# Will this change to a Trainium2 kernel pass its check?

The kernel runs 3 model parts in a row (mamba780, stable3, mt5d) on the 8 cores of one Trainium2 chip. It is written with Tile and Bass and kept as a source tree under src/, which a build step joins into one file. The check builds it, runs it in the instruction-level simulator with the race detector on, and compares the outputs with a reference. The source before the change passes.

## The change

~~~diff
--- a/src/common/consts.py
+++ b/src/common/consts.py
@@ -5,12 +5,12 @@
         nc, fixed = k.nc, k.fixed
         self.ident_f = fixed.tile("ident_f", [P, P], F4)
         self.ident = fixed.tile("ident", [P, P], BF)
-        self.ones_f = fixed.tile("ones_f", [P, P], F4)
         self.ones = fixed.tile("ones", [P, P], BF)
         nc.gpsimd.memset(self.ident_f[:], 0.0)
         select(nc, self.ident_f[:], OP.not_equal, 1.0, 1, -1)
         nc.vector.tensor_copy(self.ident[:], self.ident_f[:])
-        nc.vector.memset(self.ones_f[:], 1.0)
+        self.zero = fixed.tile("zero", [P, 512], BF)
+        nc.vector.memset(self.zero[:], 0.0)
         nc.vector.memset(self.ones[:], 1.0)
 def select(nc, tile, keep, fill, per_row, per_col, base=0):
     nc.gpsimd.affine_select(out=tile, in_=tile, compare_op=keep, fill=fill, base=base,
--- a/src/common/pe.py
+++ b/src/common/pe.py
@@ -1,8 +1,13 @@
+from src.common.types import F4
 def chain(nc, out, pairs, first=True, last=True):
     pairs = list(pairs)
     for i, (lhsT, rhs) in enumerate(pairs):
         ins = nc.tensor.matmul(out, lhsT=lhsT, rhs=rhs, start=first and i == 0, stop=last and i == len(pairs) - 1)
     return ins
+def warm(k, n):
+    ps = k.bank(4, "warm_ps", [128, 512], F4)
+    for _ in range(n):
+        k.nc.tensor.matmul(ps[:], lhsT=k.consts.ident[:], rhs=k.consts.zero[:], start=True, stop=True)
 def flip(k, out, in_):
     rows = in_.shape[0]
     return k.nc.tensor.transpose(out, in_, k.consts.ident[0:rows, 0:rows])
--- a/src/mamba780/conv.py
+++ b/src/mamba780/conv.py
@@ -13,5 +13,5 @@
 def gate(k, m):
     silu2(k, m.zS[:], m.z[:], m.zth[:])
     for i in range(NCH):
-        k.nc.gpsimd.tensor_scalar(m.zG[:, i, :], m.zS[:, i, :], m.g_o_col[:, i : i + 1], None, OP.mult)
+        k.nc.vector.tensor_scalar(m.zG[:, i, :], m.zS[:, i, :], m.g_o_col[:, i : i + 1], None, OP.mult)
 
--- a/src/mamba780/load.py
+++ b/src/mamba780/load.py
@@ -13,15 +13,15 @@
     load(m.w_z[:], ins["mamba780_w_z"].rearrange("(p j) n -> p j n", j=KT))
     load(m.w_o[:], ins["mamba780_w_o"].rearrange("(c p) n -> p c n", p=P))
 def load_small(k, m):
-    act, ins, w = k.nc.scalar, k.ins, m.work
+    act, pool, ins, w = k.nc.scalar, k.nc.gpsimd, k.ins, m.work
     m.g_a = w.tile("g_a", [P, KT], BF)
     act.dma_start(out=m.g_a[:], in_=ins["mamba780_g_a"].rearrange("(p j) -> p j", j=KT))
-    m.dt_bias = row_to_all(k, w, "dt_bias", ins["mamba780_dt_bias"], BF, queue=act)
-    m.a_log = row_to_all(k, w, "a_log", ins["mamba780_a_log"], BF, queue=act)
     m.taps = w.tile("taps", [TAPS, NU * P], BF)
     act.dma_start(out=m.taps[:, OWN:], in_=ins["mamba780_taps"][:, WIDE:])
     act.dma_start(out=m.taps[:, 0:OWN], in_=ins["mamba780_taps"][:, bass.ds(k.pid * OWN, OWN)])
+    m.g_o = w.tile("g_o", [NCH, P], BF)
+    act.dma_start(out=m.g_o[:], in_=ins["mamba780_g_o"].rearrange("(c p) -> c p", p=P))
+    m.a_log = row_to_all(k, w, "a_log", ins["mamba780_a_log"], BF)
+    m.dt_bias = row_to_all(k, w, "dt_bias", ins["mamba780_dt_bias"], BF)
     m.skip = row_to_all(k, w, "skip", ins["mamba780_skip"], BF)
-    m.g_o = w.tile("g_o", [NCH, P], BF)
-    k.nc.gpsimd.dma_start(out=m.g_o[:], in_=ins["mamba780_g_o"].rearrange("(c p) -> c p", p=P))
 
--- a/src/mamba780/norm.py
+++ b/src/mamba780/norm.py
@@ -4,6 +4,8 @@
 from src.mamba780.config import D, EPS, KT, T
 def norm(k, m):
     nc, w = k.nc, m.work
+    m.g_f = w.tile("g_f", [P, KT], F4)
+    nc.vector.tensor_copy(m.g_f[:], m.g_a[:])
     half = D // 2
     parts = w.tile("x_parts", [T, 2], F4)
     junk = m.h
@@ -19,6 +21,11 @@
         ps = k.bank((0, 6, 7)[g], f"hT_ps{g}", [P, 4, T], BF)
         for i in range(4):
             flip(k, ps[:, i, :], rows[:, 4 * g + i, :])
-        gain = m.g_a[:, 4 * g : 4 * g + 4].unsqueeze(2).to_broadcast([P, 4, T])
-        nc.vector.tensor_tensor(m.hT[:, 4 * g : 4 * g + 4, :], ps[:], gain, OP.mult)
+        if g == 1:
+            for i in range(4):
+                j = 4 * g + i
+                nc.scalar.activation(m.hT[:, j, :], ps[:, i, :], FN.Copy, scale=m.g_f[:, j : j + 1])
+        else:
+            gain = m.g_a[:, 4 * g : 4 * g + 4].unsqueeze(2).to_broadcast([P, 4, T])
+            nc.vector.tensor_tensor(m.hT[:, 4 * g : 4 * g + 4, :], ps[:], gain, OP.mult)
 
--- a/src/mamba780/small.py
+++ b/src/mamba780/small.py
@@ -10,16 +10,15 @@
     m.cols = m.work.tile("cols", [P, NU * TAPS + NCH], F4)
     nc.vector.tensor_copy(m.cols[:], ps[:, 0 : NU * TAPS + NCH])
     m.g_o_col = m.cols[:, NU * TAPS :]
-def diagonals(k, m):
-    pool, w = k.nc.gpsimd, m.work
-    for i in (3, 4, 0, 1, 2):
-        part = slice(i * TAPS, (i + 1) * TAPS)
-        wide = [P, TAPS, P]
-        pool.tensor_tensor(m.diag[:, part, :], k.consts.ident[:].unsqueeze(1).to_broadcast(wide),
-                           m.cols[:, part].unsqueeze(2).to_broadcast(wide), OP.mult)
-    half = w.tile("skip_half", [P, OWN_HEADS], F4)
-    pool.tensor_scalar(half[:], m.skip[:], 0.5, None, OP.mult)
+def diagonals(k, m, blocks):
+    for i in blocks:
+        for j in range(i * TAPS, (i + 1) * TAPS):
+            k.nc.vector.tensor_scalar(m.diag[:, j, :], k.consts.ident[:], m.cols[:, j : j + 1], None, OP.mult)
+def diagonal_skip(k, m):
+    nc = k.nc
+    half = m.work.tile("skip_half", [P, OWN_HEADS], F4)
+    nc.vector.tensor_scalar(half[:], m.skip[:], 0.5, None, OP.mult)
     for h in range(OWN_HEADS):
         part = slice((h % 2) * HE, (h % 2 + 1) * HE)
-        pool.tensor_scalar(m.diag_skip[:, h // 2, part], k.consts.ident[:, part], half[:, h : h + 1], None, OP.mult)
+        nc.vector.tensor_scalar(m.diag_skip[:, h // 2, part], k.consts.ident[:, part], half[:, h : h + 1], None, OP.mult)
 
--- a/src/schedule.py
+++ b/src/schedule.py
@@ -1,5 +1,6 @@
 from src.common.consts import Consts
 from src.common.exchange import Exchange
+from src.common.pe import warm
 from src.common.tables import LOGS, TANH, switch
 from src.common.types import BF, CORES, ENG, F4, P
 from src.mamba780 import config as mc
@@ -36,36 +37,39 @@
     m_load.load_x(k, m)
     m_load.load_small(k, m)
     m_load.load_weights(k, m)
-    s_load.load_weights(k, s, 0)
+    for i in range(3):
+        s_load.load_weights(k, s, i)
     k.consts = Consts(k)
     decay.triangles(k, m)
     s_load.load_small(k, s)
     fold.gains(k, s)
     mamba(k, m, x)
     fold.bias(k, s, 0)
+    warm(k, 6)
     fold.fold(k, s, 0)
-    k.stream.hold(out.out(k, m, x.got["mix"], x.mine["y0"]))
-    s_load.load_weights(k, s, 1)
+    out.out(k, m, x.got["mix"], x.mine["y0"])
     y0 = x.gather("y0")
+    warm(k, 12)
     s_plan.plan_cache(k, s)
     s_plan.plan_vals(k, s, 5)
-    fold.bias(k, s, 1)
-    fold.fold(k, s, 1)
     stable(k, s, x, y0)
     decoder(k, s, x)
     x.finish()
 def mamba(k, m, x):
+    warm(k, 9)
     norm.norm(k, m)
     project.project_dt(k, m)
     small.columns(k, m)
-    small.diagonals(k, m)
+    project.project_u(k, m, (3, 4), 1, k.nc.scalar.copy)
+    k.nc.vector.memset(m.uT[:, :, 0 : mc.TAPS - 1], 0.0)
     decay.steps(k, m)
-    k.nc.vector.memset(m.uT[:, :, 0 : mc.TAPS - 1], 0.0)
-    project.project_u(k, m, (3, 4), 1, k.nc.scalar.copy)
+    small.diagonals(k, m, (3, 4))
     decay.fade(k, m)
     conv.conv(k, m, (3, 4), 3)
+    small.diagonals(k, m, (0, 1, 2))
+    small.diagonal_skip(k, m)
+    project.project_u(k, m, (0, 1, 2), 2, k.nc.vector.tensor_copy)
     mix.link(k, m)
-    project.project_u(k, m, (0, 1, 2), 2, k.nc.vector.tensor_copy)
     project.project_z(k, m, (0,))
     conv.conv(k, m, (0, 1, 2), 4)
     project.project_z(k, m, (1, 2))
@@ -79,25 +83,27 @@
     soft.masks(k, s)
     scores.prepare(k, s)
     k.stream.hold(s_norm.norm(k, s, y0))
-    s_load.load_weights(k, s, 2)
     s_load.load_keys(k, s)
     s_load.load_vals(k, s, 0)
     s_norm.rows(k, s, y0)
     s_project.project(k, s, 0)
     s_project.rotate(k, s, 0)
-    s_project.project(k, s, 1)
     scores.queries(k, s)
-    fold.bias(k, s, 2)
-    fold.fold(k, s, 2)
-    s_project.rotate(k, s, 1)
-    s_project.new_scores(k, s)
-    keys.turn_keys(k, s, range(0, scores.PER))
-    s_project.project(k, s, 2)
     s_plan.plan_late(k, s)
-    for g in range(scores.BANKS):
-        if g:
-            keys.turn_keys(k, s, range(g * scores.PER, (g + 1) * scores.PER), (6, 7, 3, 4))
-        scores.scores(k, s, g)
+    for c in range(sc.B // sc.KEY_CHUNK):
+        pairs = range(c * keys.PER, (c + 1) * keys.PER)
+        keys.turn_keys(k, s, pairs, (6, 7, 3, 4))
+        for i in pairs:
+            scores.scores(k, s, i)
+        if c in (0, 2):
+            i = 1 + c // 2
+            fold.bias(k, s, i)
+            fold.fold(k, s, i)
+        if c in (1, 3):
+            s_project.project(k, s, 1 + c // 2)
+        if c == 4:
+            s_project.rotate(k, s, 1)
+            s_project.new_scores(k, s)
     s_plan.plan_vals(k, s, 3)
     s_load.load_vals(k, s, 5)
     s_load.load_out(k, s, "a")
@@ -117,8 +123,10 @@
     d_plan.plan_work(k, d)
     attend.mask(k, d)
     d_load.gain_columns(k, d)
+    warm(k, 12)
     s_out.out_a(k, s, heads, x.mine["y1a"])
     y1 = x.gather("y1a")
+    warm(k, 8)
     d_load.fold(k, d, 0, (d.w_q, d.w_k, d.w_v))
     x0 = y1[:, 0 : dc.NK, :]
     attend.self_attend(k, d, x0, x.mine["self"])
@@ -130,10 +138,12 @@
     memory.values(k, d)
     attend.cross_attend(k, d, x1, x1b, x.mine["cross"])
     mixed = x.gather("cross")
+    warm(k, 10)
     d_load.fold(k, d, 2, (d.w_gate, d.w_up))
     x2, x2b = attend.project_back(k, d, "c", mixed, d.w_co, x1)
     ffn.hidden(k, d, x2, x2b, x.mine["hidden"], lambda: switch(k, TANH))
     every = x.gather("hidden")
+    warm(k, 8)
     s_out.out_r(k, s, heads, x.mine["y1r"])
     s_out.rows_a(k, d.work, y1)
     ffn.down(k, d, every, x.mine["y2"])
--- a/src/stable3/plan.py
+++ b/src/stable3/plan.py
@@ -17,7 +17,6 @@
     s.xT = early.tile("s_xT", [P, NA + NB, B], BF)
     s.qkv = k.fixed.tile("s_qkv", [B, 3, OWN_HEADS, E], F4)
     s.q_pad = early.tile("q_pad", [B, OWN_HEADS, PAD + E + PAD], BF)
-    s.zero = early.tile("zero_q", [P, 512], BF)
     return s
 def plan_cache(k, s):
     keys, s.val_frame = k.arena.frame("keys"), k.arena.frame("vals")
--- a/src/stable3/scores.py
+++ b/src/stable3/scores.py
@@ -8,7 +8,6 @@
     return [(c, u, PAD + P * c - E * u) for c in range(BLOCKS) for u in range(UNITS) if E * u < P * (c + 1) and E * (u + 1) > P * c]
 def prepare(k, s):
     k.nc.gpsimd.memset(s.q_pad[:], 0.0)
-    k.nc.gpsimd.memset(s.zero[:], 0.0)
 def queries(k, s):
     nc = k.nc
     nc.vector.tensor_copy(s.q_pad[:, :, PAD : PAD + E], s.qkv[:, 0, :, :])
@@ -19,20 +18,20 @@
         for h in range(OWN_HEADS):
             flip(k, ps[:, h, :, :].rearrange("p a b -> p (a b)"), s.q_pad[:, h, at : at + P])
         (nc.vector.tensor_copy if i % 2 else nc.scalar.copy)(s.q[:, i, :, :], ps[:, :, :, u // SLO])
-def scores(k, s, g):
+def scores(k, s, i):
     nc = k.nc
-    todo = windows()
-    ps = k.bank((5, 0, 1)[g], f"s_ps{g}", [P, PER, UNITS * OWN_HEADS], F4)
-    nc.tensor.matmul(ps[:].rearrange("p a c -> p (a c)"), lhsT=k.consts.ident[:], rhs=s.zero[:], start=True, stop=False)
-    for j in range(PER):
-        i = g * PER + j
-        kT = turned(s, i)
-        for c in range(BLOCKS):
-            mine = [n for n, t in enumerate(todo) if t[0] == c]
-            u0, n = todo[mine[0]][1], len(mine)
-            nc.tensor.matmul(ps[:, j, u0 * OWN_HEADS : (u0 + n) * OWN_HEADS], lhsT=kT[:, c, :],
-                             rhs=s.q[:, mine[0] : mine[0] + n, :, i], start=False, stop=j == PER - 1 and c == BLOCKS - 1)
-    (nc.scalar.copy if g == 1 else nc.vector.tensor_copy)(s.s_sb[:, g * PER : (g + 1) * PER, :], ps[:])
+    g, j = divmod(i, PER)
+    if j == 0:
+        s.s_ps = k.bank((5, 0, 1)[g], f"s_ps{g}", [P, PER, UNITS * OWN_HEADS], F4)
+        nc.tensor.matmul(s.s_ps[:].rearrange("p a c -> p (a c)"), lhsT=k.consts.ident[:], rhs=k.consts.zero[:], start=True, stop=False)
+    todo, kT = windows(), turned(s, i)
+    for c in range(BLOCKS):
+        mine = [n for n, t in enumerate(todo) if t[0] == c]
+        u0, n = todo[mine[0]][1], len(mine)
+        nc.tensor.matmul(s.s_ps[:, j, u0 * OWN_HEADS : (u0 + n) * OWN_HEADS], lhsT=kT[:, c, :],
+                         rhs=s.q[:, mine[0] : mine[0] + n, :, i], start=False, stop=j == PER - 1 and c == BLOCKS - 1)
+    if j == PER - 1:
+        (nc.scalar.copy if g == 1 else nc.vector.tensor_copy)(s.s_sb[:, g * PER : (g + 1) * PER, :], s.s_ps[:])
 def by_sequence(k, s):
     s.t = []
     cols = s.s_sb[:].rearrange("p a (x l h) -> p (a x) l h", l=SLO, h=OWN_HEADS)
~~~

## Review

The diff moves loads, folds and score banks in src/schedule.py, and drops a hold around out.out. From that hunk: in what order do loads, frames and plans stand from the first line to the decoder, and which holds are there?

~~~text
$ cat -n src/schedule.py | sed -n '14,92p'
14	from src.stable3 import fold, keys, scores, soft, values
15	from src.stable3 import load as s_load
16	from src.stable3 import norm as s_norm
17	from src.stable3 import out as s_out
18	from src.stable3 import plan as s_plan
19	from src.stable3 import project as s_project
20	MESSAGES = {
21	    "mix": ((mc.T, CORES, mc.MIX), F4, True),
22	    "y0": ((mc.T, mc.MSG), F4, False),
23	    "heads": ((sc.E, sc.OWN_HEADS, sc.B), BF, False),
24	    "y1a": ((P, sc.B), BF, False),
25	    "y1r": ((sc.B, sc.COLS_R), BF, False),
26	    "self": ((P, dc.B), BF, False),
27	    "cross": ((P, dc.B), BF, False),
28	    "hidden": ((P, dc.NH * dc.B), BF, False),
29	    "y2": ((dc.B, P), BF, False),
30	}
31	def run(k, stack):
32	    k.x = x = Exchange(k, stack, MESSAGES)
33	    stack.enter_context(k.tc.manual_schedule(engines={ENG.PE, ENG.DVE, ENG.Activation, ENG.SP}))
34	    m, s = m_plan(k), s_plan.plan(k)
35	    switch(k, LOGS)
36	    m_load.load_x(k, m)
37	    m_load.load_small(k, m)
38	    m_load.load_weights(k, m)
39	    s_load.load_weights(k, s, 0)
40	    k.consts = Consts(k)
41	    decay.triangles(k, m)
42	    s_load.load_small(k, s)
43	    fold.gains(k, s)
44	    mamba(k, m, x)
45	    fold.bias(k, s, 0)
46	    fold.fold(k, s, 0)
47	    k.stream.hold(out.out(k, m, x.got["mix"], x.mine["y0"]))
48	    s_load.load_weights(k, s, 1)
49	    y0 = x.gather("y0")
50	    s_plan.plan_cache(k, s)
51	    s_plan.plan_vals(k, s, 5)
52	    fold.bias(k, s, 1)
53	    fold.fold(k, s, 1)
54	    stable(k, s, x, y0)
55	    decoder(k, s, x)
56	    x.finish()
57	def mamba(k, m, x):
58	    norm.norm(k, m)
59	    project.project_dt(k, m)
60	    small.columns(k, m)
61	    small.diagonals(k, m)
62	    decay.steps(k, m)
63	    k.nc.vector.memset(m.uT[:, :, 0 : mc.TAPS - 1], 0.0)
64	    project.project_u(k, m, (3, 4), 1, k.nc.scalar.copy)
65	    decay.fade(k, m)
66	    conv.conv(k, m, (3, 4), 3)
67	    mix.link(k, m)
68	    project.project_u(k, m, (0, 1, 2), 2, k.nc.vector.tensor_copy)
69	    project.project_z(k, m, (0,))
70	    conv.conv(k, m, (0, 1, 2), 4)
71	    project.project_z(k, m, (1, 2))
72	    conv.gate(k, m)
73	    mix.values(k, m)
74	    switch(k, LOGS)
75	    mix.mix(k, m, x.mine["mix"])
76	    x.trade("mix")
77	def stable(k, s, x, y0):
78	    s_norm.weights(k, s)
79	    soft.masks(k, s)
80	    scores.prepare(k, s)
81	    k.stream.hold(s_norm.norm(k, s, y0))
82	    s_load.load_weights(k, s, 2)
83	    s_load.load_keys(k, s)
84	    s_load.load_vals(k, s, 0)
85	    s_norm.rows(k, s, y0)
86	    s_project.project(k, s, 0)
87	    s_project.rotate(k, s, 0)
88	    s_project.project(k, s, 1)
89	    scores.queries(k, s)
90	    fold.bias(k, s, 2)
91	    fold.fold(k, s, 2)
92	    s_project.rotate(k, s, 1)
~~~

Line 48 loads weights 1 behind the hold of line 47, line 82 loads weights 2 behind the hold of line 81, and line 50 calls plan_cache. The diff puts all three weight loads at line 39. From the src/stable3/plan.py hunk: which frames hold the weight tiles, and where do plan_cache, plan_vals and plan_late place theirs?

~~~text
$ cat -n src/stable3/plan.py | sed -n '1,60p'
1	from src.common.types import BF, F4, P
2	from src.mamba780.config import T
3	from src.stable3.config import B, COLS_A, COLS_R, D, E, G, HEADS, KEY_CHUNK, NA, NB, OWN, OWN_HEADS, PAD, PAIRS, SLO, TWO, UNITS, VAL_CHUNK, VLO
4	EARLY = 44_416
5	class Stable:
6	    pass
7	def plan(k):
8	    s = Stable()
9	    proj, early = k.arena.frame("proj"), k.arena.frame("vals", skip=EARLY)
10	    s.work = early
11	    s.wA = proj.tile("wA", [P, 3, NA, OWN], BF)
12	    s.wB = proj.tile("wB", [P, 3, NB, OWN], BF)
13	    s.wC = proj.tile("wC", [P, 3, NA, OWN], BF)
14	    s.bw = k.fixed.tile("s_bw", [B, 3, OWN], F4)
15	    s.x = k.fixed.tile("s_x", [T, D], BF)
16	    s.xn = early.tile("s_xn", [T, D - 1024], BF)
17	    s.xT = early.tile("s_xT", [P, NA + NB, B], BF)
18	    s.qkv = k.fixed.tile("s_qkv", [B, 3, OWN_HEADS, E], F4)
19	    s.q_pad = early.tile("q_pad", [B, OWN_HEADS, PAD + E + PAD], BF)
20	    s.zero = early.tile("zero_q", [P, 512], BF)
21	    return s
22	def plan_cache(k, s):
23	    keys, s.val_frame = k.arena.frame("keys"), k.arena.frame("vals")
24	    s.keys = [keys.tile(f"keys{i}", [P, KEY_CHUNK * SLO * E], BF) for i in range(B // KEY_CHUNK)]
25	    s.vals = []
26	def plan_vals(k, s, n):
27	    for i in range(len(s.vals), len(s.vals) + n):
28	        pad = 64 if i == G // VAL_CHUNK - 1 else 0
29	        s.vals.append(s.val_frame.tile(f"vals{i}", [P, VAL_CHUNK * VLO * E + pad], BF))
30	def plan_late(k, s):
31	    late = k.arena.frame("proj")
32	    s.late, s.tail = late, k.arena.frame("keys", skip=57 * 1024)
33	    s.s_sb = late.tile("s_sb", [P, PAIRS, UNITS * OWN_HEADS], F4)
34	    s.p = late.tile("p_diag", [P, TWO * OWN_HEADS, VLO, G], BF)
35	    s.w_o = k.arena.frame("proj", skip=17920).tile("s_w_o", [E, HEADS, COLS_A + COLS_R], BF)
~~~

Lines 11-13 put wA, wB and wC in frame "proj"; lines 31-35 place s_sb and p_diag there again from the start, and s_w_o at 17920. The diff runs folds and projections of blocks 1 and 2 after plan_late. From k.arena in those lines: where are frames, skips and stream holds implemented, and where is each used?

~~~text
$ grep -rnE 'class Arena|class Frame|class Stream|def hold|def frame|def bank|arena\.frame|arena =|\.hold\(|def tile\(|def load\(|\.consts\b.*=|self\.fixed|ones_f|\bs\.zero|k\.consts\.zero' src
src/stable3/values.py:16:    even_odd = k.consts.ident[0:B, 0:B].rearrange("b (g a) -> b g a", a=TWO)
src/stable3/plan.py:9:    proj, early = k.arena.frame("proj"), k.arena.frame("vals", skip=EARLY)
src/stable3/plan.py:20:    s.zero = early.tile("zero_q", [P, 512], BF)
src/stable3/plan.py:23:    keys, s.val_frame = k.arena.frame("keys"), k.arena.frame("vals")
src/stable3/plan.py:31:    late = k.arena.frame("proj")
src/stable3/plan.py:32:    s.late, s.tail = late, k.arena.frame("keys", skip=57 * 1024)
src/stable3/plan.py:35:    s.w_o = k.arena.frame("proj", skip=17920).tile("s_w_o", [E, HEADS, COLS_A + COLS_R], BF)
src/stable3/scores.py:11:    k.nc.gpsimd.memset(s.zero[:], 0.0)
src/stable3/scores.py:26:    nc.tensor.matmul(ps[:].rearrange("p a c -> p (a c)"), lhsT=k.consts.ident[:], rhs=s.zero[:], start=True, stop=False)
src/stable3/out.py:10:    nc.tensor.matmul(ps[:], lhsT=s.x[:, bass.ds(k.pid * COLS_A, COLS_A)], rhs=k.consts.ident[:, FIRST:], start=True, stop=False)
src/stable3/out.py:16:    nc.tensor.matmul(ps[:], lhsT=k.consts.ident[:, FIRST:], rhs=s.x[:, bass.ds(k.pid * COLS_R + START_R, COLS_R)], start=True, stop=False)
src/mamba780/decay.py:46:        nc.tensor.matmul(ps[:], lhsT=k.consts.ident[:], rhs=m.mask[:].unsqueeze(1).to_broadcast(wide), start=True, stop=False)
src/mamba780/plan.py:7:    f, b = k.arena.frame("keys"), k.arena.frame("vals")
src/schedule.py:40:    k.consts = Consts(k)
src/schedule.py:47:    k.stream.hold(out.out(k, m, x.got["mix"], x.mine["y0"]))
src/schedule.py:81:    k.stream.hold(s_norm.norm(k, s, y0))
src/common/kern.py:6:        self.arena = Arena(tc, stack)
src/common/kern.py:9:        self.fixed = self.arena.frame("fixed")
src/common/kern.py:10:    def bank(self, number, name, shape, dtype):
src/common/arena.py:9:class Frame:
src/common/arena.py:14:    def tile(self, name, shape, dtype):
src/common/arena.py:19:class Arena:
src/common/arena.py:23:    def frame(self, region, skip=0):
src/common/arena.py:25:    def bank(self, number, name, shape, dtype):
src/common/stream.py:3:class Stream:
src/common/stream.py:6:    def load(self, dst, src):
src/common/stream.py:12:    def hold(self, ins):
src/common/consts.py:8:        self.ones_f = fixed.tile("ones_f", [P, P], F4)
src/common/consts.py:13:        nc.vector.memset(self.ones_f[:], 1.0)
src/common/exchange.py:5:        inbox, outbox = k.arena.frame("inbox"), k.fixed
src/mt5d/plan.py:8:    f = k.arena.frame("keys")
src/mt5d/plan.py:18:    d.work = k.arena.frame("vals")
src/mt5d/plan.py:19:    d.memT = k.arena.frame("proj").tile("d_memT", [P, NK, MEM], BF)
src/mt5d/ffn.py:33:    nc.tensor.matmul(yps[:], lhsT=d.own[:], rhs=k.consts.ident_f[:], start=True, stop=False)
src/build.py:158:def load(name):
~~~

The grep put Frame at src/common/arena.py:9, Arena at :19 and Stream at src/common/stream.py:3; ones_f is set and used just in consts.py lines 8 and 13. From src/common/arena.py:23: what region starts and sizes apply, and are frames of one region addressed from one base?

~~~text
$ cat -n src/common/arena.py | sed -n '1,50p'
1	from math import prod
2	from src.common.types import SIZE
3	KB = 1024
4	BANK = 2 * KB
5	SIZES = {"keys": 60 * KB, "vals": 60 * KB + 128, "proj": 37 * KB + 512, "inbox": 28 * KB, "fixed": 22 * KB}
6	LIMIT = 212_800
7	REGIONS = {name: sum(list(SIZES.values())[:i]) for i, name in enumerate(SIZES)}
8	assert sum(SIZES.values()) <= LIMIT
9	class Frame:
10	    def __init__(self, arena, region, skip=0):
11	        self.arena, self.region = arena, region
12	        self.base, self.size = REGIONS[region], SIZES[region]
13	        self.top = skip
14	    def tile(self, name, shape, dtype):
15	        at = self.top
16	        self.top += -(-prod(shape[1:]) * SIZE[dtype] // 32) * 32
17	        assert self.top <= self.size, f"region {self.region}: {name} ends at {self.top} of {self.size}"
18	        return self.arena.sbuf.tile(shape, dtype, name=name, offset=self.base + at)
19	class Arena:
20	    def __init__(self, tc, stack):
21	        self.sbuf = stack.enter_context(tc.sbuf_pool(name="arena", bufs=1))
22	        self.psum = stack.enter_context(tc.psum_pool(name="banks", bufs=1))
23	    def frame(self, region, skip=0):
24	        return Frame(self, region, skip)
25	    def bank(self, number, name, shape, dtype):
26	        return self.psum.tile(shape, dtype, name=name, offset=number * BANK)
~~~

The frame grep pointed to arena.py and stream.py for placement and holds, and the diff calls bias, fold, project, rotate and new_scores later. Searching from those names: which lines of src/stable3 read or write wA, wB, wC, s_sb, p_diag, the late frame and s_w_o?

~~~text
$ grep -rnE 'wA|wB|wC|s_sb|s\.p\b|s\.p\[|s\.late|s\.tail|s\.w_o|s\.work|s\.xT|k\.stream|k\.bank' src/stable3
src/stable3/soft.py:6:    nc, w = k.nc, s.late
src/stable3/soft.py:28:    ps = k.bank(3, "p_ps", [P, VLO, G, TWO], BF)
src/stable3/soft.py:34:    pT = s.tail.tile("pT", [P, TWO, VLO, G], BF)
src/stable3/soft.py:37:        nc.vector.tensor_scalar(s.p[:, n, :, :], pT[:, n // OWN_HEADS, :, :], s.p_mask[:, n : n + 1], None, OP.mult)
src/stable3/norm.py:12:    nc, w = k.nc, s.work
src/stable3/norm.py:28:        ps = k.bank((0, 5, 0)[g], f"s_xT_ps{g}", [P, 4, T], BF)
src/stable3/norm.py:31:        (nc.scalar.copy if g == 1 else nc.vector.tensor_copy)(s.xT[:, 4 * g : 4 * g + 4, :], ps[:, :, FIRST:])
src/stable3/values.py:4:    s.v_new = s.tail.tile("v_new", [B, OWN_HEADS, P], BF)
src/stable3/values.py:15:    ps = k.bank(4, "mix_ps_s", [P, G, TWO, OWN_HEADS], F4)
src/stable3/values.py:23:            nc.tensor.matmul(ps[0 : w.shape[1], g, :, :], lhsT=w, rhs=s.p[:, :, sl, g], start=False, stop=g == G - 1 and sl == VLO - 1)
src/stable3/project.py:6:    ps = k.bank(1 + i % 2, f"qkv_ps{i}", [B, OWN], F4)
src/stable3/project.py:7:    chain(k.nc, ps[:], ((s.xT[:, c, :], wt) for c, wt in enumerate(blocks(s, i))))
src/stable3/project.py:10:    nc, w = k.nc, s.work
src/stable3/project.py:21:    nc, w = k.nc, s.work
src/stable3/plan.py:10:    s.work = early
src/stable3/plan.py:11:    s.wA = proj.tile("wA", [P, 3, NA, OWN], BF)
src/stable3/plan.py:12:    s.wB = proj.tile("wB", [P, 3, NB, OWN], BF)
src/stable3/plan.py:13:    s.wC = proj.tile("wC", [P, 3, NA, OWN], BF)
src/stable3/plan.py:17:    s.xT = early.tile("s_xT", [P, NA + NB, B], BF)
src/stable3/plan.py:32:    s.late, s.tail = late, k.arena.frame("keys", skip=57 * 1024)
src/stable3/plan.py:33:    s.s_sb = late.tile("s_sb", [P, PAIRS, UNITS * OWN_HEADS], F4)
src/stable3/plan.py:34:    s.p = late.tile("p_diag", [P, TWO * OWN_HEADS, VLO, G], BF)
src/stable3/plan.py:35:    s.w_o = k.arena.frame("proj", skip=17920).tile("s_w_o", [E, HEADS, COLS_A + COLS_R], BF)
src/stable3/fold.py:5:    return [s.wA[:, i, j, :] for j in range(NA)] + [s.wB[:, i, j, :] for j in range(NB)]
src/stable3/fold.py:7:    ps = k.bank(3 + i % 2, f"s_bw_ps{i}", [B, OWN], F4)
src/stable3/fold.py:8:    every = blocks(s, i) + [s.wC[:, i, j, :] for j in range(NA)]
src/stable3/fold.py:20:            nc.vector.scalar_tensor_tensor(w, s.wC[:, i, c, :], gain[:, at : at + 1], w, OP.mult, OP.add)
src/stable3/scores.py:16:    s.q = s.work.tile("q_win", [P, len(todo), OWN_HEADS, PAIRS], BF)
src/stable3/scores.py:18:        ps = k.bank(3 + i % 2, f"q_ps{i}", [P, OWN_HEADS, PAIRS, 2], BF)
src/stable3/scores.py:25:    ps = k.bank((5, 0, 1)[g], f"s_ps{g}", [P, PER, UNITS * OWN_HEADS], F4)
src/stable3/scores.py:35:    (nc.scalar.copy if g == 1 else nc.vector.tensor_copy)(s.s_sb[:, g * PER : (g + 1) * PER, :], ps[:])
src/stable3/scores.py:38:    cols = s.s_sb[:].rearrange("p a (x l h) -> p (a x) l h", l=SLO, h=OWN_HEADS)
src/stable3/scores.py:40:        ps = k.bank((2, 3, 4, 6)[h], f"t_ps{h}", [B, SLO, P], F4)
src/stable3/load.py:20:    k.stream.load(s.wA[:, i, :, :], w[0:START_B, :].rearrange("(p s) n -> p s n", s=NA))
src/stable3/load.py:21:    k.stream.load(s.wB[:, i, :, :], w[START_B:START_C, :].rearrange("(p s) n -> p s n", s=NB))
src/stable3/load.py:22:    k.stream.load(s.wC[:, i, :, :], w[START_C:D, :].rearrange("(p s) n -> p s n", s=NA))
src/stable3/load.py:27:        k.stream.load(t[:].rearrange("p (b n) -> p b n", b=KEY_CHUNK), src[:, b : b + KEY_CHUNK, :])
src/stable3/load.py:32:        k.stream.load(t[:, 0 : VAL_CHUNK * VLO * E].rearrange("p (g n) -> p g n", g=VAL_CHUNK), src[:, g : g + VAL_CHUNK, :])
src/stable3/load.py:36:    k.stream.load(s.w_o[:, :, at : at + n], w[:, :, bass.ds(first, n)])
src/stable3/out.py:9:    ps = k.bank(1, "y1_a_ps", [COLS_A, B], F4)
(45 lines in all)
~~~

The diff keeps calls to fold.gains, fold.bias and fold.fold from the schedule but moves blocks 1 and 2 late into the key loop. From the name fold.fold: which tiles, bank numbers and engines does a fold read and write, and do its outputs lie in the weight tiles?

~~~text
$ cat -n src/stable3/fold.py | sed -n '1,50p'
1	from src.common.pe import chain
2	from src.common.types import F4, FN, OP, P
3	from src.stable3.config import B, NA, NB, OWN
4	def blocks(s, i):
5	    return [s.wA[:, i, j, :] for j in range(NA)] + [s.wB[:, i, j, :] for j in range(NB)]
6	def bias(k, s, i):
7	    ps = k.bank(3 + i % 2, f"s_bw_ps{i}", [B, OWN], F4)
8	    every = blocks(s, i) + [s.wC[:, i, j, :] for j in range(NA)]
9	    chain(k.nc, ps[:], ((s.bias[:, c : c + 1].to_broadcast([P, B]), w) for c, w in enumerate(every)))
10	    k.nc.scalar.copy(s.bw[:, i, :], ps[:])
11	def gains(k, s):
12	    s.gain_f = k.fixed.tile("s_gain_f", [P, NA + NB + NA], F4)
13	    k.nc.gpsimd.tensor_copy(s.gain_f[:], s.gain[:])
14	def fold(k, s, i):
15	    nc, gain = k.nc, s.gain_f
16	    for c, w in enumerate(blocks(s, i)):
17	        nc.scalar.activation(w, w, FN.Copy, scale=gain[:, c : c + 1])
18	        if c < NA:
19	            at = NA + NB + c
20	            nc.vector.scalar_tensor_tensor(w, s.wC[:, i, c, :], gain[:, at : at + 1], w, OP.mult, OP.add)
~~~

wA starts where s_sb starts; fold.py lines 5-20 read wA, wB and wC and write wA and wB, and bias uses bank 3+i%2. Sizes remain open. From the names in plan.py and scores.py: what values do NA, NB, OWN, B, KEY_CHUNK, PAIRS and UNITS have?

~~~text
$ grep -rnE '^[A-Z][A-Z_, ]* = |^from src.stable3.config|^def |^(KT|NU)\b' src/stable3
src/stable3/soft.py:4:from src.stable3.config import B, G, TWO, OWN_HEADS, SCALE, SHI, SLO, VHI, VLO
src/stable3/soft.py:5:def soft(k, s):
src/stable3/soft.py:38:def masks(k, s):
src/stable3/norm.py:5:from src.stable3.config import D, EPS, FIRST, NA, NB, START_B, START_C
src/stable3/norm.py:6:def weights(k, s):
src/stable3/norm.py:11:def norm(k, s, y0):
src/stable3/norm.py:33:def rows(k, s, y0):
src/stable3/config.py:1:B = 96
src/stable3/config.py:2:FIRST = 32
src/stable3/config.py:3:D = 2560
src/stable3/config.py:4:HEADS, OWN_HEADS, E = 32, 4, 80
src/stable3/config.py:5:OWN = OWN_HEADS * E
src/stable3/config.py:6:PAST = 128
src/stable3/config.py:7:SCALE = 0.111803399
src/stable3/config.py:8:EPS = 1e-6
src/stable3/config.py:9:TURN = 10
src/stable3/config.py:10:NA, NB = 8, 4
src/stable3/config.py:11:START_B, START_C = 1024, 1536
src/stable3/config.py:12:SHI, SLO = 32, 4
src/stable3/config.py:13:PAIRS = B // 2
src/stable3/config.py:14:BLOCKS = 5
src/stable3/config.py:15:UNITS = 2 * SLO
src/stable3/config.py:16:PAD = 128
src/stable3/config.py:17:VHI, VLO, TWO = 16, 8, 2
src/stable3/config.py:18:G = B // TWO
src/stable3/config.py:19:COLS_A, COLS_R, START_R = 128, 192, 1024
src/stable3/config.py:20:KEY_CHUNK, VAL_CHUNK = 12, 6
src/stable3/values.py:2:from src.stable3.config import B, E, G, OWN_HEADS, TWO, VAL_CHUNK, VLO
src/stable3/values.py:3:def new_values(k, s):
src/stable3/values.py:7:def pads(k, s):
src/stable3/values.py:9:def window(s, g, sl):
src/stable3/values.py:13:def values(k, s, mixT):
src/stable3/project.py:3:from src.stable3.config import B, E, OWN, OWN_HEADS, TURN
src/stable3/project.py:5:def project(k, s, i):
src/stable3/project.py:9:def rotate(k, s, i):
src/stable3/project.py:20:def new_scores(k, s):
src/stable3/plan.py:3:from src.stable3.config import B, COLS_A, COLS_R, D, E, G, HEADS, KEY_CHUNK, NA, NB, OWN, OWN_HEADS, PAD, PAIRS, SLO, TWO, UNITS, VAL_CHUNK, VLO
src/stable3/plan.py:4:EARLY = 44_416
src/stable3/plan.py:7:def plan(k):
src/stable3/plan.py:22:def plan_cache(k, s):
(71 lines in all)
~~~

The bank grep gave s_ps0 to s_ps2 banks 5, 0 and 1, while project.py line 6 gives qkv_ps bank 1+i%2, so blocks 0 and 2 share bank 1 with s_ps2. From keys.turn_keys in the diff: which pairs and banks does it take per call, and which engines drain them?

~~~text
$ cat -n src/stable3/keys.py | sed -n '1,40p'
1	from src.common.pe import flip
2	from src.common.types import BF, P
3	from src.stable3.config import BLOCKS, KEY_CHUNK
4	PER = KEY_CHUNK // 2
5	def turned(s, i):
6	    return s.keys[i // PER][:].rearrange("p (a c n) -> p a c n", a=PER, c=BLOCKS)[:, i % PER, :, :]
7	def turn_keys(k, s, pairs, banks=(6, 7)):
8	    for i in pairs:
9	        ps = k.bank(banks[i % len(banks)], f"kT_ps{i}", [P, BLOCKS, P], BF)
10	        pair = turned(s, i)
11	        for c in range(BLOCKS):
12	            flip(k, ps[:, c, :], pair[:, c, :])
13	        (k.nc.scalar.copy if i % 5 in (1, 3) else k.nc.vector.tensor_copy)(pair, ps[:])
~~~

Keys come in 96/12 = 8 chunks of 6 pairs. wA spans 3*8*320*2 = 15360 bytes; s_sb, 48*32*4 = 6144 bytes, lies on it from byte 0. The block 2 fold and project use wA after s_sb is allocated. How does the Tile pool order or refuse tiles of overlapping explicit offset?

~~~text
$ grep -rnE 'overlap|released|deadlock|offset is not None|offset=offset' lib/concourse/tile.py
(library or docs, not printed)
~~~

That grep showed the placement rule of pools nowhere; src/common/arena.py:18 and :26 pass offset to a pool's tile call. Which pages or sources say what a second tile at an overlapping offset does to the first, above all for a later use of the first?

~~~text
$ grep -rnE '(offset.*(overlap|release|alloc|tile))|overlapping (tile|slot|bytes|range)|after (its|it was|the) release|use.after.(free|release)|released (tile|slot|before)|(implicit|automatic)[a-z]* release|later (tile|alloc)' docs
(library or docs, not printed)
~~~

The grep pointed to the Tile page, docs/trainium-docs/programming-models/02-tile.md, lines 48-61: SBUF and PSUM tiles placed by hand may overlap, and a tile's first write waits until earlier-written tiles on those bytes are used for the last time. Still open for wA under s_sb: is that wait on whole tiles or on bytes, and what befalls an access to wA issued after s_sb's first write?

~~~text
$ cat -n docs/trainium-docs/programming-models/02-tile.md | sed -n '44,66p'
(library or docs, not printed)
~~~

Tile page line 48 settles it: the first write of a tile placed by offset waits until every earlier-written tile that shares bytes with it is past its last use, and the rule speaks of tiles, not of parts of them. So s_sb's first write must wait for wA's last use. From the diff's scores hunk and the grep's line 35: at which pair, given PER, and on which engine, is that write issued?

~~~text
$ cat -n src/stable3/scores.py | sed -n '1,38p'
1	from src.common.pe import flip
2	from src.common.types import BF, F4, P
3	from src.stable3.config import B, BLOCKS, E, OWN_HEADS, PAD, PAIRS, SHI, SLO, UNITS
4	from src.stable3.keys import turned
5	BANKS = 3
6	PER = PAIRS // BANKS
7	def windows():
8	    return [(c, u, PAD + P * c - E * u) for c in range(BLOCKS) for u in range(UNITS) if E * u < P * (c + 1) and E * (u + 1) > P * c]
9	def prepare(k, s):
10	    k.nc.gpsimd.memset(s.q_pad[:], 0.0)
11	    k.nc.gpsimd.memset(s.zero[:], 0.0)
12	def queries(k, s):
13	    nc = k.nc
14	    nc.vector.tensor_copy(s.q_pad[:, :, PAD : PAD + E], s.qkv[:, 0, :, :])
15	    todo = windows()
16	    s.q = s.work.tile("q_win", [P, len(todo), OWN_HEADS, PAIRS], BF)
17	    for i, (_, u, at) in enumerate(todo):
18	        ps = k.bank(3 + i % 2, f"q_ps{i}", [P, OWN_HEADS, PAIRS, 2], BF)
19	        for h in range(OWN_HEADS):
20	            flip(k, ps[:, h, :, :].rearrange("p a b -> p (a b)"), s.q_pad[:, h, at : at + P])
21	        (nc.vector.tensor_copy if i % 2 else nc.scalar.copy)(s.q[:, i, :, :], ps[:, :, :, u // SLO])
22	def scores(k, s, g):
23	    nc = k.nc
24	    todo = windows()
25	    ps = k.bank((5, 0, 1)[g], f"s_ps{g}", [P, PER, UNITS * OWN_HEADS], F4)
26	    nc.tensor.matmul(ps[:].rearrange("p a c -> p (a c)"), lhsT=k.consts.ident[:], rhs=s.zero[:], start=True, stop=False)
27	    for j in range(PER):
28	        i = g * PER + j
29	        kT = turned(s, i)
30	        for c in range(BLOCKS):
31	            mine = [n for n, t in enumerate(todo) if t[0] == c]
32	            u0, n = todo[mine[0]][1], len(mine)
33	            nc.tensor.matmul(ps[:, j, u0 * OWN_HEADS : (u0 + n) * OWN_HEADS], lhsT=kT[:, c, :],
34	                             rhs=s.q[:, mine[0] : mine[0] + n, :, i], start=False, stop=j == PER - 1 and c == BLOCKS - 1)
35	    (nc.scalar.copy if g == 1 else nc.vector.tensor_copy)(s.s_sb[:, g * PER : (g + 1) * PER, :], ps[:])
36	def by_sequence(k, s):
37	    s.t = []
38	    cols = s.s_sb[:].rearrange("p a (x l h) -> p (a x) l h", l=SLO, h=OWN_HEADS)
~~~

Line 35, with PER = 48/3 = 16, puts s_sb's first write on the vector engine at pair 15. Chunk 2 holds pairs 12 to 17, so the diff issues that write before fold 2's vector work on wA in chunk 2 and project 2's reads in chunk 3. Open: vals bytes, gate timing, load queues and bank 4 of warm. Does the check report a cycle?

## Verdict

1. The change loads weight blocks 0 to 2 at the start and puts bias/fold 1 and 2 and project 1 and 2 into the key loop, after plan_late.
2. wA starts at byte 0 of "proj" and takes 3*8*320*2 = 15360 bytes (plan.py:9-11). s_sb starts there too and takes 48*32*4 = 6144 bytes (plan.py:31-33). s_sb's first write waits until wA, as one tile that shares bytes with it, is past its last use, so disjoint bytes of block 2 do not help.
3. Before, fold 2 (schedule.py:91) and project 2 were issued ahead of the score loop, so every such use of wA preceded s_sb's first write.
4. Now scores issues that write, nc.vector.tensor_copy (scores.py:35), when pair 15 ends bank group 0. Chunk 2 covers pairs 12-17. In the same chunk, after the pairs, come bias 2 and fold 2, whose scalar_tensor_tensor on wA runs on the same vector engine (fold.py:16-20); project 2 reads wA in chunk 3 (project.py:7, fold.py:5). DVE is manually ordered (schedule.py:33), so the copy waits for work that stands behind it.
5. PSUM bank 1: qkv_ps2 in chunk 3 precedes s_ps2, opened at pair 32 in chunk 5, so project 2 and scores do not cross there.
6. Open, weighed lower: the early vals bytes, the load queue without the hold on out.out, and warm's bank 4.
The cycle in 4 weighs most and fires: a deadlock, likely found by the build.

Forecast: deadlock.

## The check

~~~text
tile_stack_mamba780_stable3_mt5d.py: 41 modules, 1159 lines
E   concourse.bass_interp.DeadlockException: Deadlock detected!
E   Tile v_new_1597 (needed by I-1598, InstMemset from src/stable3/values.py:5) is waiting for a slot of tag 'offset=59904 bytes=1024 bufs=1 align_bytes=32' of pool 'arena' (bufs=1); live tiles on the bytes of that tag's free slots: keys7_634.
E   Tile a_mask_2029 (needed by I-2030, InstMemset from src/mt5d/attend.py:27) is waiting for a slot of tag 'offset=61440 bytes=384 bufs=1 align_bytes=32' of pool 'arena' (bufs=1); live tiles on the bytes of that tag's free slots: vals0_635.
E   Tile s_sb_795 (needed by I-1062, InstTensorCopy from src/stable3/scores.py:34) is waiting for a slot of tag 'offset=123008 bytes=6144 bufs=1 align_bytes=32' of pool 'arena' (bufs=1); live tiles on the bytes of that tag's free slots: wA_149.
E   Tile kT_ps23_1152 (needed by I-1153, InstMatmult from src/common/pe.py:13) is waiting for a slot of tag 'offset=8192 bytes=2048 bufs=1 align_bytes=32' of pool 'banks' (bufs=1); all of that tag's slots are held by kT_ps19_1124.
E   Tile vals6_1510 (needed by I-1513, InstDMACopy from src/common/stream.py:7) is waiting for a slot of tag 'offset=107520 bytes=7680 bufs=1 align_bytes=32' of pool 'arena' (bufs=1); live tiles on the bytes of that tag's free slots: q_win_722, s_xT_155.
E   If the tiles on a line above must be live at the same time, raise bufs= for their tag or give some of them another tag.
E   If tiles on the same bytes must be live at the same time, give one of them other bytes, for example with offset= or a larger ring window.
Core 0 deadlocked waiting for tile slot v_new_1597 (space=SB, bytes=131072, tag=Some("offset=59904 bytes=1024 bufs=1 align_bytes=32_arena_95")) in I-1598
Core 0 deadlocked waiting for tile slot a_mask_2029 (space=SB, bytes=49152, tag=Some("offset=61440 bytes=384 bufs=1 align_bytes=32_arena_95")) in I-2030
Core 0 deadlocked waiting for tile slot s_sb_795 (space=SB, bytes=786432, tag=Some("offset=123008 bytes=6144 bufs=1 align_bytes=32_arena_95")) in I-1062
Core 0 deadlocked waiting for tile slot kT_ps23_1152 (space=PSUM, bytes=262144, tag=Some("offset=8192 bytes=2048 bufs=1 align_bytes=32_banks_98")) in I-1153
Core 0 deadlocked waiting for tile slot vals6_1510 (space=SB, bytes=983040, tag=Some("offset=107520 bytes=7680 bufs=1 align_bytes=32_arena_95")) in I-1513
(cores stuck: [0]; every core's waits and its program are in check.log)
1 failed
~~~

## Finding the cause

The check reports a deadlock in which s_sb waits for a slot while wA is live. With block tiles, s_sb's 6144 bytes would meet blocks 0 and 1 (5120 bytes each), while block 2 starts at 10240. From the s.wA grep, load.py:20 fills wA: what does that load look like, and do other lines of the file address it?

~~~text
$ cat -n src/stable3/load.py | sed -n '1,40p'
1	from concourse import bass
2	from src.common.bcast import row_to_all
3	from src.common.types import BF, P
4	from src.stable3.config import B, COLS_A, COLS_R, D, E, G, KEY_CHUNK, NA, NB, SLO, START_B, START_C, START_R, TWO, VAL_CHUNK, VLO
5	def load_small(k, s):
6	    pool, ins, f = k.nc.gpsimd, k.ins, k.fixed
7	    cols = []
8	    for name in ("b_a", "g_a"):
9	        t = f.tile("s_" + name, [P, NA + NB + NA], BF)
10	        v = ins["stable3_" + name]
11	        pool.dma_start(out=t[:, 0:NA], in_=v[0:START_B].rearrange("(p s) -> p s", s=NA))
12	        pool.dma_start(out=t[:, NA : NA + NB], in_=v[START_B:START_C].rearrange("(p s) -> p s", s=NB))
13	        pool.dma_start(out=t[:, NA + NB :], in_=v[START_C:D].rearrange("(p s) -> p s", s=NA))
14	        cols.append(t)
15	    s.bias, s.gain = cols
16	    s.cos = row_to_all(k, f, "cos", ins["stable3_cos"][0, :], BF, rows=B)
17	    s.sin = row_to_all(k, f, "sin", ins["stable3_sin"][0, :], BF, rows=B)
18	def load_weights(k, s, i):
19	    w = k.ins["stable3_w_" + "qkv"[i]]
20	    k.stream.load(s.wA[:, i, :, :], w[0:START_B, :].rearrange("(p s) n -> p s n", s=NA))
21	    k.stream.load(s.wB[:, i, :, :], w[START_B:START_C, :].rearrange("(p s) n -> p s n", s=NB))
22	    k.stream.load(s.wC[:, i, :, :], w[START_C:D, :].rearrange("(p s) n -> p s n", s=NA))
23	def load_keys(k, s):
24	    src = k.ins["stable3_k_past"].rearrange("b h (sh sl) e -> (h sh) b (sl e)", sl=SLO)
25	    for i, t in enumerate(s.keys):
26	        b = i * KEY_CHUNK
27	        k.stream.load(t[:].rearrange("p (b n) -> p b n", b=KEY_CHUNK), src[:, b : b + KEY_CHUNK, :])
28	def load_vals(k, s, first):
29	    src = k.ins["stable3_v_past"].rearrange("(g a) h (sh sl) e -> (a h sh) g (sl e)", a=TWO, sl=VLO)
30	    for i in range(first, len(s.vals)):
31	        t, g = s.vals[i], i * VAL_CHUNK
32	        k.stream.load(t[:, 0 : VAL_CHUNK * VLO * E].rearrange("p (g n) -> p g n", g=VAL_CHUNK), src[:, g : g + VAL_CHUNK, :])
33	def load_out(k, s, which):
34	    w = k.ins["stable3_w_o"].rearrange("(h e) n -> e h n", e=E)
35	    first, n, at = {"a": (k.pid * COLS_A, COLS_A, 0), "r": (k.pid * COLS_R + START_R, COLS_R, COLS_A)}[which]
36	    k.stream.load(s.w_o[:, :, at : at + n], w[:, :, bass.ds(first, n)])
~~~

The load grep shows wA filled per block in load.py. The diff moves rotate 1 and new_scores into chunk 4, between key turns. From project.py: which banks and tiles do they take, and does any of them read wA or lie in "proj"?

~~~text
$ cat -n src/stable3/project.py | sed -n '1,40p'
1	from src.common.pe import chain
2	from src.common.types import AX, F4, OP
3	from src.stable3.config import B, E, OWN, OWN_HEADS, TURN
4	from src.stable3.fold import blocks
5	def project(k, s, i):
6	    ps = k.bank(1 + i % 2, f"qkv_ps{i}", [B, OWN], F4)
7	    chain(k.nc, ps[:], ((s.xT[:, c, :], wt) for c, wt in enumerate(blocks(s, i))))
8	    k.nc.vector.tensor_tensor(s.qkv[:, i, :, :].rearrange("b h e -> b (h e)"), ps[:], s.bw[:, i, :], OP.add)
9	def rotate(k, s, i):
10	    nc, w = k.nc, s.work
11	    x = s.qkv[:, i, :, :]
12	    lo, hi = x[:, :, 0:TURN], x[:, :, TURN : 2 * TURN]
13	    n = [B, OWN_HEADS, TURN]
14	    cos, sin = (t[:].unsqueeze(1).to_broadcast(n) for t in (s.cos, s.sin))
15	    part = [w.tile(f"turn{i}{j}", n, F4) for j in range(4)]
16	    for t, a, b in zip(part, (lo, hi, hi, lo), (cos, sin, cos, sin)):
17	        nc.vector.tensor_tensor(t[:], a, b, OP.mult)
18	    nc.vector.tensor_tensor(lo, part[0][:], part[1][:], OP.subtract)
19	    nc.vector.tensor_tensor(hi, part[2][:], part[3][:], OP.add)
20	def new_scores(k, s):
21	    nc, w = k.nc, s.work
22	    prod = w.tile("s_prod", [B, OWN_HEADS, E], F4)
23	    nc.vector.tensor_tensor(prod[:], s.qkv[:, 0, :, :], s.qkv[:, 1, :, :], OP.mult)
24	    s.s_new = w.tile("s_new", [B, OWN_HEADS], F4)
25	    nc.vector.tensor_reduce(s.s_new[:], prod[:], AX.X, OP.add)
~~~

A per-block wA needs a change at each line that names it. The earlier grep covered src/stable3 in part, cut at 40 of 45 lines. Which lines of the whole of src/ name wA?

~~~text
$ grep -rnE '\bwA\b|"wA' src
src/stable3/plan.py:11:    s.wA = proj.tile("wA", [P, 3, NA, OWN], BF)
src/stable3/fold.py:5:    return [s.wA[:, i, j, :] for j in range(NA)] + [s.wB[:, i, j, :] for j in range(NB)]
src/stable3/load.py:20:    k.stream.load(s.wA[:, i, :, :], w[0:START_B, :].rearrange("(p s) n -> p s n", s=NA))
~~~

The failed build named s_sb, keys7, vals0 and q_win as stuck or live. From the s_sb line of the message and the diff's schedule hunk: in what order do fold, project, scores and the later loads now stand in the changed schedule?

~~~text
$ cat -n src/schedule.py | sed -n '78,130p'
78	    switch(k, LOGS)
79	    mix.mix(k, m, x.mine["mix"])
80	    x.trade("mix")
81	def stable(k, s, x, y0):
82	    s_norm.weights(k, s)
83	    soft.masks(k, s)
84	    scores.prepare(k, s)
85	    k.stream.hold(s_norm.norm(k, s, y0))
86	    s_load.load_keys(k, s)
87	    s_load.load_vals(k, s, 0)
88	    s_norm.rows(k, s, y0)
89	    s_project.project(k, s, 0)
90	    s_project.rotate(k, s, 0)
91	    scores.queries(k, s)
92	    s_plan.plan_late(k, s)
93	    for c in range(sc.B // sc.KEY_CHUNK):
94	        pairs = range(c * keys.PER, (c + 1) * keys.PER)
95	        keys.turn_keys(k, s, pairs, (6, 7, 3, 4))
96	        for i in pairs:
97	            scores.scores(k, s, i)
98	        if c in (0, 2):
99	            i = 1 + c // 2
100	            fold.bias(k, s, i)
101	            fold.fold(k, s, i)
102	        if c in (1, 3):
103	            s_project.project(k, s, 1 + c // 2)
104	        if c == 4:
105	            s_project.rotate(k, s, 1)
106	            s_project.new_scores(k, s)
107	    s_plan.plan_vals(k, s, 3)
108	    s_load.load_vals(k, s, 5)
109	    s_load.load_out(k, s, "a")
110	    scores.by_sequence(k, s)
111	    soft.soft(k, s)
112	    values.new_values(k, s)
113	    values.pads(k, s)
114	    values.values(k, s, x.mine["heads"][:])
115	def decoder(k, s, x):
116	    d = d_plan.plan(k)
117	    d_load.load_small(k, d)
118	    d_load.load_weights(k, d, ((d.w_q, "w_q"), (d.w_k, "w_k"), (d.w_v, "w_v"), (d.mem, "mem"), (d.w_ck, "w_ck"), (d.w_cv, "w_cv")))
119	    d_load.load_weights(k, d, ((d.w_o, "w_o"), (d.w_cq, "w_cq"), (d.w_co, "w_co")))
120	    s_load.load_out(k, s, "r")
121	    d_load.load_weights(k, d, ((d.w_gate, "w_gate"), (d.w_up, "w_up"), (d.w_down, "w_down")))
122	    heads = x.gather("heads")
123	    d_plan.plan_work(k, d)
124	    attend.mask(k, d)
125	    d_load.gain_columns(k, d)
126	    warm(k, 12)
127	    s_out.out_a(k, s, heads, x.mine["y1a"])
128	    y1 = x.gather("y1a")
129	    warm(k, 8)
130	    d_load.fold(k, d, 0, (d.w_q, d.w_k, d.w_v))
~~~

wA is named in plan.py:11, fold.py:5 and load.py:20, the complete list in src/. project.py:5-25 shows rotate and new_scores on s.work with no wA; the schedule has project 1 in chunk 1 and project 2 in chunk 3. With wA split by block at unchanged offsets, does the build order s_sb's first write at pair 15?

The message names s_sb_795, whose copy at scores.py:34 waits for wA_149. Tile frees wA as a whole, and its last use is project 2. The changed schedule puts fold 2 after the pairs of chunk 2 (schedule.py:98-101) and project 2 in chunk 3 (102-103). The vector engine meets s_sb's first write at pair 15, inside chunk 2 (pairs 12-17), and behind it stands fold 2's vector work on wA: a cycle. Moving fold 2 and project 2 into the key loop, behind that write, set it off. The bytes never clash: s_sb is 0-6144 of "proj"; wA's blocks take 5120 each, so block 2 starts at 10240, and blocks 0 and 1 have their last use in project 0 and in project 1 of chunk 1. Three block tiles let Tile see this. The kT_ps23, v_new, a_mask and vals6 waits likely follow from the same stop.

~~~diff
--- a/src/stable3/fold.py
+++ b/src/stable3/fold.py
@@ -2,7 +2,7 @@
 from src.common.types import F4, FN, OP, P
 from src.stable3.config import B, NA, NB, OWN
 def blocks(s, i):
-    return [s.wA[:, i, j, :] for j in range(NA)] + [s.wB[:, i, j, :] for j in range(NB)]
+    return [s.wA[i][:, j, :] for j in range(NA)] + [s.wB[:, i, j, :] for j in range(NB)]
 def bias(k, s, i):
     ps = k.bank(3 + i % 2, f"s_bw_ps{i}", [B, OWN], F4)
     every = blocks(s, i) + [s.wC[:, i, j, :] for j in range(NA)]
--- a/src/stable3/load.py
+++ b/src/stable3/load.py
@@ -17,7 +17,7 @@
     s.sin = row_to_all(k, f, "sin", ins["stable3_sin"][0, :], BF, rows=B)
 def load_weights(k, s, i):
     w = k.ins["stable3_w_" + "qkv"[i]]
-    k.stream.load(s.wA[:, i, :, :], w[0:START_B, :].rearrange("(p s) n -> p s n", s=NA))
+    k.stream.load(s.wA[i][:], w[0:START_B, :].rearrange("(p s) n -> p s n", s=NA))
     k.stream.load(s.wB[:, i, :, :], w[START_B:START_C, :].rearrange("(p s) n -> p s n", s=NB))
     k.stream.load(s.wC[:, i, :, :], w[START_C:D, :].rearrange("(p s) n -> p s n", s=NA))
 def load_keys(k, s):
--- a/src/stable3/plan.py
+++ b/src/stable3/plan.py
@@ -8,7 +8,7 @@
     s = Stable()
     proj, early = k.arena.frame("proj"), k.arena.frame("vals", skip=EARLY)
     s.work = early
-    s.wA = proj.tile("wA", [P, 3, NA, OWN], BF)
+    s.wA = [proj.tile(f"wA{i}", [P, NA, OWN], BF) for i in range(3)]
     s.wB = proj.tile("wB", [P, 3, NB, OWN], BF)
     s.wC = proj.tile("wC", [P, 3, NA, OWN], BF)
     s.bw = k.fixed.tile("s_bw", [B, 3, OWN], F4)
~~~

The build likely orders the kernel, since s_sb's first write then waits for wA0 and wA1 alone, both used up by chunk 1. The run likely passes on all 8 cores, as bytes and arithmetic are unchanged; a second cycle hidden behind this one is the remaining risk.

~~~text
tile_stack_mamba780_stable3_mt5d.py: 41 modules, 1159 lines
Relative error of output 0 in the simulator: 4.136e-03
Relative error of output 1 in the simulator: 5.132e-03
Relative error of output 2 in the simulator: 7.882e-03
1 passed
~~~

The fix was run again with one part left out at a time (lines of the changed kernel):
- src/stable3/fold.py:5: needed; without it: E   TypeError: list indices must be integers or slices, not tuple
- src/stable3/load.py:20: needed; without it: E   TypeError: list indices must be integers or slices, not tuple
- src/stable3/plan.py:11: needed; without it: E   AssertionError: in_.size() = 327680, out.size() = 7680 in_.shape = (128, 8, 320), out.shape = (3, 8, 320)

## Why

In the changed src/schedule.py, scores issues s_sb's first write on the vector engine at pair 15, in chunk 2. Fold 2's vector work on wA stands behind it on that manually ordered engine, and project 2 reads wA in chunk 3. Both tiles start at byte 0 of "proj", and the build stopped with s_sb_795 waiting while wA_149 was live. Splitting wA into three tiles at unchanged offsets, with the schedule kept, passed: s_sb's 6144 bytes meet blocks 0 and 1, not block 2, which starts at 10240. The runs do not separate fold 2 from project 2, nor test the other four listed waits singly.

In these versions, s_sb's first write held where each wA tile on its bytes had its last use issued earlier, and failed where uses of one such tile came behind it.

Read before the verdict: src/schedule.py:14-92, src/stable3/plan.py:1-60, src/common/arena.py:1-50, src/stable3/fold.py:1-50, src/stable3/keys.py:1-40, docs/trainium-docs/programming-models/02-tile.md:44-66, src/stable3/scores.py:1-38.
